# Will this change to a Trainium2 kernel pass its check?

The kernel runs 3 model parts in a row (olmo, olmoed, whisper) on the 8 cores of one Trainium2 chip. It is written with Tile and Bass and kept as a source tree under src/, which a build step joins into one file. The check builds it, runs it in the instruction-level simulator with the race detector on, and compares the outputs with a reference. The source before the change passes.

## The change

~~~diff
--- a/src/common/layout.py
+++ b/src/common/layout.py
@@ -22,7 +22,7 @@
     ],
     [
         TILE(0) + NORM,
-        [("heads", 576), ("x", 384), ("squares", 768), ("sums", 768), ("mean", 384), ("var", 384), ("inv", 384), ("hid_T", 960), ("high", 384), ("low", 384), ("nat", 512)],
+        [("heads", 576), ("x", 384), ("squares", 768), ("sums", 768), ("share", 512), ("mean", 384), ("var", 384), ("inv", 384), ("hid_T", 960), ("high", 384), ("low", 384), ("nat", 512)],
         [("even", 2560), ("odd", 2560), ("mixed", 1920)],
     ],
 ]
--- a/src/common/order.py
+++ b/src/common/order.py
@@ -15,4 +15,9 @@
 def chain(*stages):
     for stage in stages:
         yield from stage
+def warmth(arena, bank, data):
+    while True:
+        out = arena.bank(bank, [data.shape[0], data.shape[1]])
+        arena.nc.tensor.matmul(out[:], arena.consts.ident[:], data, start=True, stop=True)
+        yield 400, 0
 
--- a/src/olmo/config.py
+++ b/src/olmo/config.py
@@ -8,8 +8,8 @@
 TURN_BANKS = (4, 5)
 GAP_OUT = 4000
 GAP_FEED = 600
-GAP_SEND, GAP_SETTLE = 4000, 4000
+GAP_SEND, GAP_SETTLE = 8500, 8500
 CREDIT = 16
 CREDITS = {"own0": 9}
-SETTLE_CREDITS = {"partials": 1, "own0": 2}
+SETTLE_CREDITS = {"partials": 2, "own0": 4}
 
--- a/src/olmoed/config.py
+++ b/src/olmoed/config.py
@@ -1,11 +1,11 @@
 from src.common.heads import HeadsConfig
 EPS = 1e-5
 BANKS = {"qk0": 6, "v0": 7, "row": 7, "qT": 7, "kT": 7, "pT0": 7, "sums0": 6, "mix0": 7, "y0": 6}
-HEADS = HeadsConfig(eps=EPS, scale=0.088388348, gap=4000, gap_mix=4500, banks=BANKS)
+HEADS = HeadsConfig(eps=EPS, scale=0.088388348, gap=6500, gap_mix=4500, banks=BANKS)
 LANE_BANKS = (6, 7)
 EXPERTS = 4
 GAP_SEND = 4000
-CREDITS = {"ss": 2, "mix0": 1, "own0": 26, "partials": 0}
+CREDITS = {"ss": 3, "mix0": 2, "own0": 26, "partials": 0}
 GAP = 300
 WAIT = 2700
 
--- a/src/schedule.py
+++ b/src/schedule.py
@@ -1,6 +1,6 @@
 from src.common.arena import Arena, Lane
 from src.common.consts import ENGINES, P
-from src.common.order import chain, finish, weave
+from src.common.order import chain, finish, warmth, weave
 from src.common.rope import tables
 from src.common.stream import Stream
 from src.common.transpose import to_natural
@@ -71,10 +71,11 @@
         vec3.flip(0)
         mine = block.settle()
         nat = arena.sb("nat_2", [P, 2048])
-        finish(last.enter(mine))
-        side = weave(last.attend(), to_natural(arena, (4, 5), last.input, nat))
-        finish(side)
+        warm = warmth(arena, 5, made[0][0][:].rearrange("p h a e -> p (h a e)"))
+        weave(last.enter(mine), warm)
+        side = chain(to_natural(arena, (4,), last.input, nat), warm)
+        weave(last.attend(), side)
         nc.scalar.dma_start(out=outs[1], in_=nat[:])
-        finish(chain(last.cross(memory), last.feed(outs[2])))
+        weave(chain(last.cross(memory), last.feed(outs[2])), warm)
         arena.close()
 
--- a/src/whisper/block.py
+++ b/src/whisper/block.py
@@ -38,12 +38,12 @@
         self.input = self.send(mine)
         self.own = self.arena.sb("own_3", [P, 2, c.T], F32)
         self.nc.vector.tensor_copy(self.own[:], mine[:, :, : c.T])
-        yield 300, 2500
+        yield 300, 3000
     def attend(self):
         lane, nc, v = self.lane, self.nc, self.vec
         expect_heads(lane)
         h = layer_norm(lane, self.x, self.sums, v("g_a"), v("b_a"))
-        yield 300, 0
+        yield 300, 2400
         heads = yield from self_attention(lane, h, self.wt, {"q": v("b_q"), "k": v("b_k")}, self.bias_v, self.q_self, (0, 1, 2, 3, 7))
         y = yield from project_heads(lane, heads, self.wt["o"])
         expect_own(lane, "x_all_3", c.T)
@@ -51,12 +51,12 @@
             self.wt[k].done()
         add_own(nc, self.own, y, v("b_o"))
         self.send_own()
-        yield 1500, 2500
+        yield 1500, 3000
     def cross(self, memory):
         lane, v = self.lane, self.vec
         expect_partials(lane)
         h = layer_norm(lane, self.x, self.sums, v("g_c"), v("b_c"))
-        yield 300, 0
+        yield 300, 2400
         partial = yield from cross_attention(lane, h, self.wt["cq"], v("b_cq"), self.q_cross, memory)
         mixed = yield from merge(lane, partial)
         expect_own(lane, "x_all_3", c.T)
@@ -65,12 +65,12 @@
         self.wt["co"].done()
         add_own(self.nc, self.own, y, v("b_co"))
         self.send_own()
-        yield 2000, 2500
+        yield 2000, 3000
     def feed(self, out):
         lane, v = self.lane, self.vec
         h = layer_norm(lane, self.x, self.sums, v("g_m"), v("b_m"))
         terms = split_own(lane, self.own, v("b_down"))
-        yield 300, 0
+        yield 300, 2400
         every = yield from feed(lane, h, self.wt, v("b_up"))
         finish(lane, every, terms, out)
 
--- a/src/whisper/cross.py
+++ b/src/whisper/cross.py
@@ -9,7 +9,7 @@
     nc, T, arena = lane.nc, c.T, lane.arena
     split_queries(nc, q, heads_T(lane, 5, wq, lambda k: h[:, k, :], T), bias_q)
     wq.done()
-    yield 1800, 300
+    yield 1800, 800
     partial = arena.sb("partial.0", [T, WORDS + 2 * c.HEADS], F32)
     low = partial[:, WORDS + c.HEADS :]
     out, weights, turned = arena.bank(6, [T, c.HEADS, 64]), [], []
--- a/src/whisper/ffn.py
+++ b/src/whisper/ffn.py
@@ -24,7 +24,7 @@
             nc.tensor.matmul(a[:], hid[:, f, :], w["down"][f][:, n * 512 : n * 512 + a.shape[1]], start=f == 0, stop=f == HID - 1)
     w["down"].done()
     every = send_partials(lane, accs, mine, "rs_in_3", c.T)
-    yield 5000, 4000
+    yield 5000, 3500
     return every
 def split_own(lane, own, bias):
     nc = lane.nc
--- a/src/whisper/norm.py
+++ b/src/whisper/norm.py
@@ -19,13 +19,14 @@
     return exchange["x"][:].rearrange("p r (m t) -> p (r m) t", m=2), exchange["sums"]
 def layer_norm(lane, x, sums, gain, bias):
     nc, T, half = lane.nc, c.T, c.KT // 2
+    share = lane.sb("share", [c.OWNERS, P], F32)
+    nc.gpsimd.memset(share[:], 1.0 / c.D)
     total = lane.bank("V", [P, 2, T])
-    flat = total[:].rearrange("p i t -> p (i t)")
-    nc.tensor.matmul(flat, lane.consts.ones32[: c.OWNERS, :], sums[: c.OWNERS, :], start=True, stop=True)
+    nc.tensor.matmul(total[:].rearrange("p i t -> p (i t)"), share[:], sums[: c.OWNERS, :], start=True, stop=True)
     mean, var, inv = (lane.sb(n, [P, 1, T], F32) for n in ("mean", "var", "inv"))
-    nc.vector.tensor_scalar(mean[:, 0, :], total[:, 0, :], 1.0 / c.D, None, op0=ALU.mult)
+    nc.vector.tensor_copy(mean[:, 0, :], total[:, 0, :])
     nc.vector.tensor_tensor(var[:], mean[:], mean[:], op=ALU.mult)
-    nc.vector.scalar_tensor_tensor(var[:, 0, :], total[:, 1, :], 1.0 / c.D, var[:, 0, :], op0=ALU.mult, op1=ALU.subtract)
+    nc.vector.tensor_tensor(var[:, 0, :], total[:, 1, :], var[:, 0, :], op=ALU.subtract)
     nc.scalar.activation(inv[:], var[:], ACT.Ln, bias=lane.consts.eps(c.EPS))
     nc.scalar.activation(inv[:], inv[:], ACT.Exp, scale=-0.5)
     t, h = lane.arena.sb("ln_t", [P, c.KT, T]), lane.arena.sb("ln_h", [P, c.KT, T])
~~~

## Review

The change adds a warmth generator that issues extra matmuls into a bank, adds a tile named share to a layout, and moves several gaps and credits. The first question is how src/schedule.py orders the last block.

~~~text
$ cat -n src/schedule.py | sed -n '1,80p'
1	from src.common.arena import Arena, Lane
2	from src.common.consts import ENGINES, P
3	from src.common.order import chain, finish, weave
4	from src.common.rope import tables
5	from src.common.stream import Stream
6	from src.common.transpose import to_natural
7	from src.common.vectors import Vectors, load_all
8	from src.olmo import config as olmo_config
9	from src.olmo import plan as olmo_plan
10	from src.olmo import stages as olmo
11	from src.olmoed import config as olmoed_config
12	from src.olmoed import stages as olmoed
13	from src.whisper import block as whisper
14	from src.whisper import config as whisper_config
15	from src.whisper import memory as whisper_memory
16	from src.whisper import plan as whisper_plan
17	ORDERED = {ENGINES.PE, ENGINES.Activation, ENGINES.DVE, ENGINES.Pool, ENGINES.SP}
18	def load_rope(arena, w1, w2):
19	    raw = [arena.sb(n, [P, 3, 64]) for n in ("cos_raw", "sin_raw")]
20	    gains = arena.sb("gain_rows", [1, 2, 512])
21	    loads = []
22	    for i, (w, part) in enumerate(((w1, slice(0, 2)), (w2, slice(2, 3)))):
23	        loads += [(t[:, part, :], w[k].rearrange("(g p) e -> p g e", p=P)) for k, t in zip(("cos", "sin"), raw)]
24	        loads += [(gains[:, i, 256 * j : 256 * (j + 1)], w[k].unsqueeze(0)) for j, k in enumerate(("g_qn", "g_kn"))]
25	    load_all(arena.tc, arena.nc.scalar, loads, [*raw, gains], "rope")
26	    return lambda i: tables(arena, i, 5, gains[:, i // 2, :], *(t[:, i, :] for t in raw))
27	def run(tc, ins, outs):
28	    nc = tc.nc
29	    layers = {n: {k.removeprefix(n + "_"): v for k, v in ins.items() if k.startswith(n + "_")} for n in ("olmo", "olmoed", "whisper")}
30	    w1, w2, w3 = layers.values()
31	    with tc.manual_schedule(engines=ORDERED):
32	        arena = Arena(tc)
33	        stream, vec, vec3 = Stream(arena), Vectors(arena, 1), Vectors(arena, 2)
34	        pid = nc.vector.partition_id()
35	        x_nat = [olmo.load_x(arena, w1, 0)]
36	        table = load_rope(arena, w1, w2)
37	        lane = lambda i, banks, credits: Lane(arena, i, banks, stream, credits)
38	        weights = olmo_plan.attention_weights(stream, w1)
39	        memory = whisper_memory.Memory(arena, stream, w3, vec)
40	        blocks = olmo_plan.glu_blocks(stream, w1)
41	        block = olmoed.Block(arena, lane(0, olmoed_config.LANE_BANKS, olmoed_config.CREDITS), stream, w2, vec)
42	        stream.allow(3)
43	        x_nat.append(olmo.load_x(arena, w1, 1))
44	        for name, src in (("olmo_g_a2", w1["g_a2"]), ("olmo_g_m2", w1["g_m2"]), ("olmoed_g_a", w2["g_a"]), ("olmoed_g_m", w2["g_m"]), ("whisper_b_ck", w3["b_ck"])):
45	            vec.add(name, src)
46	        gates = arena.sb("gates", [P, olmoed_config.EXPERTS])
47	        vec.load(nc.sync, [(gates, w2["gates"]), (memory.bias, w3["b_cv"].partition_broadcast(P))])
48	        stream.allow(olmo_config.CREDIT - 3)
49	        values, made = [arena.sb(f"values_{i}", [P, 256]) for i in range(3)], []
50	        def aside():
51	            vec.flip(5)
52	            made.append(table(2))
53	            yield 300, 0
54	        first = olmo.Layer(arena, lane(0, olmo_config.LANE_BANKS, olmo_config.CREDITS), vec)
55	        side = weave(first.attend(x_nat, weights, [lambda: table(0), lambda: table(1)], values[:2], aside()), memory.fill())
56	        a, b = (olmo.TokenTile(first, g) for g in range(2))
57	        lanes = [lane(i, olmo_config.SETTLE_BANKS, c) for i, c in enumerate((olmo_config.SETTLE_CREDITS, {}))]
58	        finish(weave(a.feed(blocks, olmo_config.GAP_FEED), chain(first.attend_second(), side or ())))
59	        side = weave(chain(a.send(lanes[0]), a.settle(lanes[0])), b.feed(blocks, 0))
60	        finish(weave(block.attend(a.x, made[0], values[2:], pid), side))
61	        pause = lambda: iter([(olmoed_config.WAIT, 0)])
62	        stores = [olmo.store(arena, t, g, outs[0], (6, 7)) for g, t in enumerate((a, b))]
63	        last = whisper.Block(arena, lane(1, whisper_config.BANKS, whisper_config.CREDITS), stream, w3, vec3)
64	        last.load()
65	        side = chain(b.send(lanes[1]), pause(), b.settle(lanes[1]), *stores)
66	        finish(weave(block.experts(gates), side))
67	        whisper_plan.add_vectors(vec3, w3, whisper_plan.own_columns(nc.sync))
68	        vec3.load(nc.sync)
69	        last.prepare()
70	        finish(block.send())
71	        vec3.flip(0)
72	        mine = block.settle()
73	        nat = arena.sb("nat_2", [P, 2048])
74	        finish(last.enter(mine))
75	        side = weave(last.attend(), to_natural(arena, (4, 5), last.input, nat))
76	        finish(side)
77	        nc.scalar.dma_start(out=outs[1], in_=nat[:])
78	        finish(chain(last.cross(memory), last.feed(outs[2])))
79	        arena.close()
~~~

The diff shows share added with 512 bytes to the layout group that starts with heads. The question is which tiles lie in each region of src/common/layout.py and how the regions follow one another.

~~~text
$ cat -n src/common/layout.py | sed -n '1,80p'
1	PAGE = 4096
2	SLOT_BYTES = 8192
3	SLOTS = 16
4	FIXED = [("ident", 256), ("mask", 256), ("ones", 256), ("ones32", 512), ("ident32", 512), ("scalars", 32), ("probe", 32), ("pick_2", 32), ("pick_4", 32)]
5	FIXED += [("vec_1", 128), ("vec_2", 352), ("mem_kT", 4608), ("mem_v", 3840)]
6	FIXED += [(f"{k}_{i}", 1024) for i in range(3) for k in ("cos_table", "sin_table")]
7	FIXED += [("kT_1", 1024), ("kT_2", 512)] + [(f"values_{i}", 512) for i in range(3)] + [("own", 1024), ("own_out", 512), ("gates", 32)]
8	ROT = [("rot_0", 1024), ("rot_1", 1024), ("qT", 1024)]
9	HEADS = [("pT_0", 512), ("pT_1", 1024), ("mixT_0", 512), ("mixT_1", 512)]
10	TILE = lambda g: [(f"{n}_{g}", 512) for n in ("yg", "sq", "row")]
11	NORM = [("log", 512), ("rbc", 256), ("part0", 1024), ("part1", 1024)]
12	LANES = [
13	    [
14	        ROT + [("rope_a", 1024), ("rope_b", 1024)],
15	        ROT + [("ss_rows", 512)],
16	        ROT + HEADS + [("probs_0", 512), ("probs_1", 1024)],
17	        ROT + HEADS + [("recip_0", 1024), ("recip_1", 1024)],
18	        TILE(0) + TILE(1) + NORM,
19	        [("sq_a", 1024), ("sq_b", 1024)],
20	        [("kT", 576), ("v", 640), ("shifted", 1920), ("weights", 960), ("weightsT", 960), ("inverse", 1920)],
21	        [("cross_0", 1536), ("cross_1", 1536), ("cross_2", 1536), ("crossT_0", 1152), ("crossT_1", 1152), ("partial", 704)],
22	    ],
23	    [
24	        TILE(0) + NORM,
25	        [("heads", 576), ("x", 384), ("squares", 768), ("sums", 768), ("mean", 384), ("var", 384), ("inv", 384), ("hid_T", 960), ("high", 384), ("low", 384), ("nat", 512)],
26	        [("even", 2560), ("odd", 2560), ("mixed", 1920)],
27	    ],
28	]
29	SMALL = [
30	    [("ss_all", 512), ("rows_0", 512), ("rows_1", 512), ("ss", 32), ("factors", 32), ("scales", 32), ("top", 32), ("r", 32), ("factor", 32)],
31	    [("rows_0", 512), ("all_sums", 768), ("top", 32), ("merge_top", 96), ("merge_sum", 96), ("merge_w", 160), ("merge_s", 160), ("merge_r", 96)],
32	]
33	GLU = [("clamped", 1024), ("sig", 1024), ("pre", 1024), ("hid", 512), ("hidT_0", 512), ("hidT_1", 512)]
34	PAGES = [
35	    ["x_nat_0", "mix_all_0", "rs_out_0", "mix_all_2", "rs_out_2", "nat_2", "rs_out_3"],
36	    ["x_nat_1", "mix_all_1", "rs_out_1", "nat_0"],
37	    ["y_all_0", "rs_in_0", "h_all_2"],
38	    ["y_all_1", "rs_in_1", "nat_1"],
39	    ["y2_all_0", "rs_in_2"],
40	    ["y2_all_1", "out_all"],
41	    [["xT_1"]],
42	    [],
43	    ["hT_2", "x4T"],
44	]
45	OVER_PAGES = {
46	    1: [("mix_all_3", 4608), ("x_all_3", 3072), ("ln_t", 1920), ("ln_h", 1920), ("partials", 5440)],
47	    6: [("bias_v", 640), ("q_self", 960), ("q_cross", 960), ("own_3", 768), ("rs_in_3", 4096)],
48	    8: [("cos_raw", 384), ("sin_raw", 384), ("gain_rows", 2048), ("vec_rows_1", 256), ("vec_rows_2", 256), ("bias_cv", 640)],
49	}
50	def build_plan():
51	    plan = {}
52	    def put(entries, at, suffix=""):
53	        for name, size in entries:
54	            plan[name + suffix] = (at, size)
55	            at += -(-size // 32) * 32
56	        return at
57	    at = put(FIXED + GLU, 0)
58	    for lane, groups in enumerate(LANES):
59	        at = put(SMALL[lane], at, f".{lane}")
60	        at = max(put(group, at, f".{lane}") for group in groups)
61	    for i, names in enumerate(PAGES):
62	        end = put(OVER_PAGES.get(i, ()), at)
63	        assert end <= at + PAGE * (len(PAGES) - i)
64	        for name in names:
65	            put([(name, PAGE)] if isinstance(name, str) else [(name[0], 2 * PAGE)], at)
66	        at += PAGE
67	    return plan, at
~~~

The placement gives lane 1's second group 5888 bytes before, 6400 after, against 7040 for even, odd and mixed, so the sizes printed move no offset after lane 1's groups. Share now lies at 2496 to 3008 from the start of lane 1's groups (576, 384, 768 and 768 before it), where part0 also lies. The diff adds warmth to src/common/order.py beside chain. The question is how weave and finish end, since warmth never returns.

~~~text
$ cat -n src/common/order.py | sed -n '1,40p'
1	def weave(main, side=None):
2	    budget = 0
3	    for _, gap in main:
4	        budget += gap
5	        while side is not None and budget > 0:
6	            step = next(side, None)
7	            if step is None:
8	                side = None
9	            else:
10	                budget -= max(step[0], 150)
11	    return side
12	def finish(side):
13	    for _ in side or ():
14	        pass
15	def chain(*stages):
16	    for stage in stages:
17	        yield from stage
~~~

Weave stops pulling its side when main ends, so to_natural may stay unfinished. The schedule passes two banks to to_natural before and the change passes one. The question is how many steps to_natural yields, with what cost, and how it uses the banks.

~~~text
$ cat -n src/common/transpose.py | sed -n '1,60p'
1	from src.common.consts import BF16, P
2	def flip(arena, bank, blocks, out, copy):
3	    nc, rows, n = arena.nc, blocks[0].shape[0], blocks[0].shape[1]
4	    t = arena.bank(bank, [P, len(blocks), rows], BF16)
5	    for j, b in enumerate(blocks):
6	        nc.tensor.transpose(t[:n, j, :], b, arena.consts.ident[:rows, :rows])
7	    copy(out, t[:n])
8	def tiles_of(view, first, count):
9	    return [view[:, j * P : (j + 1) * P] for j in range(first, first + count)]
10	def to_channels(arena, banks, natural, out, tiles=16):
11	    copies = (arena.nc.scalar.copy, arena.nc.vector.tensor_copy)
12	    for i, k in enumerate(range(0, tiles, 8)):
13	        n = min(8, tiles - k)
14	        flip(arena, banks[i % len(banks)], tiles_of(natural, k, n), out[:, k : k + n, :], copies[i % 2])
15	        yield 70 * n, 0
16	def to_natural(arena, banks, xT, out, tokens=P, tiles=16):
17	    for i, k in enumerate(range(0, tiles, 8)):
18	        n = min(8, tiles - k)
19	        bank = arena.bank(banks[i % len(banks)], [P, n, P], BF16)
20	        for j in range(n):
21	            arena.nc.tensor.transpose(bank[:tokens, j, :], xT[:, k + j, :], arena.consts.ident[:])
22	        yield 70 * n, 0
23	        arena.nc.scalar.copy(out[:, k * P : (k + n) * P].rearrange("t (j p) -> t j p", j=n), bank[:tokens])
~~~

The schedule drives enter, attend, cross and feed of the last block. The question is which tiles and gaps src/whisper/block.py uses in each of them.

~~~text
$ cat -n src/whisper/block.py | sed -n '1,80p'
1	from src.common.consts import F32, P
2	from src.whisper import config as c
3	from src.whisper import plan
4	from src.whisper.cross import cross_attention, expect_partials, merge
5	from src.whisper.ffn import feed, finish, split_own
6	from src.whisper.norm import expect_own, layer_norm, send_own
7	from src.whisper.project import accumulate, add_own
8	from src.whisper.selfattn import expect_heads, project_heads, self_attention
9	class Block:
10	    def __init__(self, arena, lane, stream, w, vec):
11	        self.arena, self.lane, self.nc, self.stream, self.w = arena, lane, arena.nc, stream, w
12	        self.vec = lambda k: vec[f"whisper_{k}"]
13	    def load(self):
14	        s, w = self.stream, self.w
15	        at = plan.own_columns(self.nc.sync)
16	        self.wt = {k: s.k_tiles(w[f"w_{k}"]) for k in ("q", "k", "v")}
17	        self.wt["o"] = plan.self_out(s, w["w_o"], at)
18	        self.wt["cq"] = s.k_tiles(w["w_cq"])
19	        self.wt["co"] = plan.cross_out(s, w["w_co"], at)
20	        self.wt |= {k: s.k_tiles(w[f"w_{k}"]) for k in ("up", "down")}
21	    def prepare(self):
22	        nc = self.nc
23	        self.bias_v = self.arena.sb("bias_v", [P, c.COLS])
24	        self.q_self, self.q_cross = (self.arena.sb(n, [P, c.HEADS, c.T]) for n in ("q_self", "q_cross"))
25	        nc.sync.dma_start(out=self.bias_v[:], in_=self.w["b_v"].partition_broadcast(P))
26	        for q in (self.q_self, self.q_cross):
27	            nc.gpsimd.memset(q[:], 0.0)
28	    def send(self, x):
29	        x, self.sums = send_own(self.lane, x)
30	        self.x = x[:, : c.KT, : c.T]
31	        return x
32	    def send_own(self):
33	        x = self.lane.sb("x", [P, 2, c.T])
34	        self.nc.vector.tensor_copy(x[:], self.own[:])
35	        self.send(x)
36	    def enter(self, mine):
37	        expect_own(self.lane, "x4T", P)
38	        self.input = self.send(mine)
39	        self.own = self.arena.sb("own_3", [P, 2, c.T], F32)
40	        self.nc.vector.tensor_copy(self.own[:], mine[:, :, : c.T])
41	        yield 300, 2500
42	    def attend(self):
43	        lane, nc, v = self.lane, self.nc, self.vec
44	        expect_heads(lane)
45	        h = layer_norm(lane, self.x, self.sums, v("g_a"), v("b_a"))
46	        yield 300, 0
47	        heads = yield from self_attention(lane, h, self.wt, {"q": v("b_q"), "k": v("b_k")}, self.bias_v, self.q_self, (0, 1, 2, 3, 7))
48	        y = yield from project_heads(lane, heads, self.wt["o"])
49	        expect_own(lane, "x_all_3", c.T)
50	        for k in ("q", "k", "v"):
51	            self.wt[k].done()
52	        add_own(nc, self.own, y, v("b_o"))
53	        self.send_own()
54	        yield 1500, 2500
55	    def cross(self, memory):
56	        lane, v = self.lane, self.vec
57	        expect_partials(lane)
58	        h = layer_norm(lane, self.x, self.sums, v("g_c"), v("b_c"))
59	        yield 300, 0
60	        partial = yield from cross_attention(lane, h, self.wt["cq"], v("b_cq"), self.q_cross, memory)
61	        mixed = yield from merge(lane, partial)
62	        expect_own(lane, "x_all_3", c.T)
63	        y = lane.bank("U", [P, 2, c.T])
64	        accumulate(self.nc, y, [(self.wt["co"][k], mixed[:, k, :]) for k in range(c.KT)])
65	        self.wt["co"].done()
66	        add_own(self.nc, self.own, y, v("b_co"))
67	        self.send_own()
68	        yield 2000, 2500
69	    def feed(self, out):
70	        lane, v = self.lane, self.vec
71	        h = layer_norm(lane, self.x, self.sums, v("g_m"), v("b_m"))
72	        terms = split_own(lane, self.own, v("b_down"))
73	        yield 300, 0
74	        every = yield from feed(lane, h, self.wt, v("b_up"))
75	        finish(lane, every, terms, out)
~~~

The lines show to_natural costing 560 a step, so the 2400 gap after layer_norm in attend can pull both steps and the closing copy. The diff also moves several credits. The question is how src/common/stream.py spends those credits and where it can block.

~~~text
$ cat -n src/common/stream.py | sed -n '1,80p'
1	from collections import deque
2	from concourse import mybir
3	from src.common.layout import SLOT_BYTES, SLOTS
4	SLOT = SLOT_BYTES // 2
5	ROW = 512
6	class Weights:
7	    def __init__(self, stream, uses):
8	        self.stream, self.views, self.uses = stream, [], uses
9	    def __getitem__(self, k):
10	        while k >= len(self.views):
11	            self.stream.queue.popleft()()
12	        return self.views[k]
13	    def done(self):
14	        self.uses -= 1
15	        self.stream.pump()
16	class Stream:
17	    def __init__(self, arena):
18	        self.arena, self.nc, self.tc = arena, arena.nc, arena.tc
19	        self.next, self.owner = 0, [None] * SLOTS
20	        self.queue, self.gate, self.credit = deque(), None, 0
21	        self.loaded = [self.tc.alloc_semaphore(f"loaded{i}") for i in range(SLOTS)]
22	    def free(self):
23	        owner = self.owner[self.next % SLOTS]
24	        return owner is None or owner.uses <= 0
25	    def pump(self):
26	        while self.queue and self.credit > 0 and self.free():
27	            self.credit -= 1
28	            self.queue.popleft()()
29	    def allow(self, count, behind=None):
30	        self.credit, self.gate = count, behind
31	        self.pump()
32	    def take(self, weights):
33	        i = self.next % SLOTS
34	        self.next += 1
35	        assert self.owner[i] is None or self.owner[i].uses <= 0, f"slot {i} is taken before its last reader"
36	        self.owner[i] = weights
37	        return i, self.arena.slot(i)
38	    def load(self, weights, pieces):
39	        i, slot = self.take(weights)
40	        with self.tc.tile_critical(name=f"load{self.next}", done={(self.loaded[i], 16 * len(pieces)): [slot[:]]}) as section:
41	            for view, src in pieces:
42	                self.nc.sync.dma_start(out=view(slot), in_=src).then_inc(self.loaded[i], 16)
43	        if self.gate is not None:
44	            info = mybir.DependencyInfo(mybir.DependencyClass.Sync, mybir.DependencyReason.DATA)
45	            self.tc.add_manual_dep(section, self.gate.ins.name, info, reason="the stream pauses for an exchange")
46	            self.gate = None
47	        return slot
48	    def scratch(self, shape):
49	        out = Weights(self, 1)
50	        view = lambda t: t[:, : shape[1] * shape[2]].rearrange("p (a b) -> p a b", a=shape[1])
51	        self.queue.append(lambda: out.views.append(view(self.take(out)[1])))
52	        return out
53	    def k_tiles(self, ws, cols=None, first=0, count=None, uses=1, width=None):
54	        ws = ws if isinstance(ws, list) else [ws]
55	        count = count or ws[0].shape[0] // 128
56	        cols = cols or slice(0, width or ws[0].shape[1])
57	        width = cols.stop - cols.start
58	        total = width * len(ws)
59	        out, per_slot = Weights(self, uses), SLOT // total
60	        def start(j, n):
61	            pieces = []
62	            for i, w in enumerate(ws):
63	                for c in range(0, width, ROW if width > 2 * ROW else width):
64	                    e = min(c + ROW, width) if width > 2 * ROW else width
65	                    src = w[first + 128 * j : first + 128 * (j + n), cols.start + c : cols.start + e].rearrange("(j p) c -> p j c", p=128)
66	                    view = lambda t, a=i * width + c, b=i * width + e: t[:, : n * total].rearrange("p (j c) -> p j c", j=n)[:, :, a:b]
67	                    pieces.append((view, src))
68	            slot = self.load(out, pieces)
69	            out.views += [slot[:, k * total : (k + 1) * total] for k in range(n)]
70	        for j in range(0, count, per_slot):
71	            self.queue.append(lambda j=j: start(j, min(per_slot, count - j)))
72	        return out
~~~

The lines show pump taking a slot when it has no owner or when done has brought its owner's uses to 0, and credit merely moving that moment, in one ring order. The diff puts the warm matmuls in bank 5. The question is where src/whisper/cross.py yields while a tile in that bank is still in use.

~~~text
$ cat -n src/whisper/cross.py | sed -n '1,80p'
1	from src.common.consts import ACT, ALU, AXIS_X, BF16, CORES, F32, P
2	from src.common.exchange import ROWS
3	from src.common.transpose import flip
4	from src.whisper import config as c
5	from src.whisper.memory import TILES
6	from src.whisper.project import heads_T, split_queries
7	WORDS = c.COLS // 2
8	def cross_attention(lane, h, wq, bias_q, q, memory):
9	    nc, T, arena = lane.nc, c.T, lane.arena
10	    split_queries(nc, q, heads_T(lane, 5, wq, lambda k: h[:, k, :], T), bias_q)
11	    wq.done()
12	    yield 1800, 300
13	    partial = arena.sb("partial.0", [T, WORDS + 2 * c.HEADS], F32)
14	    low = partial[:, WORDS + c.HEADS :]
15	    out, weights, turned = arena.bank(6, [T, c.HEADS, 64]), [], []
16	    def score(j):
17	        s = arena.bank(2 * (j % 3), [T, c.FRAMES], banks=2)
18	        rows, e = (P if j < 4 else 64), arena.sb(f"cross_{j % 3}.0", [T, c.FRAMES])
19	        for r, n in ((0, 512), (512, 256)):
20	            nc.tensor.matmul(s[:, r : r + n], q[:rows, j, :], memory.kT[:rows, j // 2, r : r + n], start=True, stop=True)
21	        top = low[:, j : j + 1]
22	        nc.vector.reduce_max(top, s[:], axis=AXIS_X)
23	        nc.vector.tensor_scalar(top, top, -c.SCALE, None, op0=ALU.mult)
24	        nc.scalar.activation(e[:], s[:], ACT.Exp, bias=top, scale=c.SCALE, accum_out=partial[:, WORDS + j : WORDS + j + 1])
25	        weights.append(e)
26	    def turn(j):
27	        eT = arena.sb(f"crossT_{j % 2}.0", [P, TILES, T])
28	        blocks = [weights[j][:, r * P : (r + 1) * P] for r in range(TILES)]
29	        flip(arena, 7, blocks, eT[:], nc.scalar.copy)
30	        turned.append(eT)
31	    def value(j):
32	        for r in range(TILES):
33	            nc.tensor.matmul(out[:, j, :], turned[j][:, r, :], memory.v[:, r, j, :], start=r == 0, stop=r == TILES - 1)
34	    for j in range(3):
35	        score(j)
36	    for j in range(c.HEADS + 1):
37	        if j < c.HEADS:
38	            turn(j)
39	        if j + 3 < c.HEADS:
40	            score(j + 3)
41	        if j:
42	            value(j - 1)
43	    nc.vector.tensor_copy(partial[:, :WORDS].bitcast(BF16).rearrange("t (h e) -> t h e", h=c.HEADS), out[:])
44	    yield 5000, 0
45	    return partial
46	def expect_partials(lane):
47	    lane.line.expect({"partials": lane.arena.sb("partials", [c.T, CORES, WORDS + 2 * c.HEADS], F32)})
48	def merge(lane, partial):
49	    nc, T, arena, H = lane.nc, c.T, lane.arena, c.HEADS
50	    x = lane.line.exchange
51	    every = x["partials"]
52	    x.gather("partials", partial[:], ROWS)
53	    lane.close()
54	    yield 0, 3000
55	    pairs = every[:].rearrange("t (g b) w -> t g b w", b=2)
56	    sums, low = pairs[:, :, :, WORDS : WORDS + H], pairs[:, :, :, WORDS + H :]
57	    top, total = (lane.sb(n, [T, c.GROUPS, 1, H], F32) for n in ("merge_top", "merge_sum"))
58	    w = lane.sb("merge_w", [T, c.GROUPS, 2, H], F32)
59	    wide = lambda t: t[:].to_broadcast([T, c.GROUPS, 2, H])
60	    nc.vector.tensor_tensor(top[:, :, 0, :], low[:, :, 0, :], low[:, :, 1, :], op=ALU.min)
61	    nc.vector.tensor_tensor(w[:], wide(top), low, op=ALU.subtract)
62	    nc.scalar.activation(w[:], w[:], ACT.Exp)
63	    scaled = lane.sb("merge_s", [T, c.GROUPS, 2, H], F32)
64	    nc.vector.tensor_tensor(scaled[:], w[:], sums, op=ALU.mult)
65	    nc.vector.tensor_tensor(total[:, :, 0, :], scaled[:, :, 0, :], scaled[:, :, 1, :], op=ALU.add)
66	    nc.vector.reciprocal(total[:], total[:])
67	    ratio = lane.sb("merge_r", [T, c.GROUPS, 2, H])
68	    nc.vector.tensor_tensor(ratio[:], w[:], wide(total), op=ALU.mult)
69	    shape, halves = [T, c.GROUPS, H, 64], []
70	    for b, name in enumerate(("even.1", "odd.1")):
71	        half = arena.sb(name, shape)
72	        o = pairs[:, :, b, :WORDS].bitcast(BF16).rearrange("t g (h e) -> t g h e", h=H)
73	        for g in range(c.GROUPS):
74	            nc.vector.tensor_tensor(half[:, g], o[:, g], ratio[:, g, b, :].unsqueeze(2).to_broadcast([T, H, 64]), op=ALU.mult)
75	        halves.append(half[:].rearrange("t g h e -> t (g h e)"))
76	    mixed = arena.sb("mixed.1", [P, c.KT, T])
77	    for i, copy in enumerate((nc.scalar.copy, nc.vector.tensor_copy)):
78	        bank = arena.bank((4, 5)[i], [P, c.KT // 2, T])
79	        for k in range(c.KT // 2):
80	            j = i * c.KT // 2 + k
~~~

Cross attention takes two banks at 2*(j%3), bank 5 among them. The last block drives self_attention with banks 0, 1, 2, 3 and 7. The question is how src/whisper/selfattn.py uses those banks.

~~~text
$ cat -n src/whisper/selfattn.py | sed -n '1,75p'
1	from src.common.consts import ACT, ALU, AXIS_X, CORES, F32, P
2	from src.common.exchange import ROWS
3	from src.common.transpose import flip
4	from src.whisper import config as c
5	from src.whisper.project import accumulate, heads_T, split_queries
6	def self_attention(lane, h, w, bias, bias_v, q, banks):
7	    nc, T, arena, k = lane.nc, c.T, lane.arena, lane.consts
8	    x = lambda j: h[:, j, :]
9	    split_queries(nc, q, heads_T(lane, banks[0], w["q"], x, T), bias["q"])
10	    keys = heads_T(lane, banks[1], w["k"], x, T)
11	    kT, v = lane0(arena, "kT", [P, 3, T]), lane0(arena, "v", [T, c.COLS])
12	    nc.vector.tensor_tensor(kT[:, :2, :], keys[:, :2, :], bias["k"][:, :2].unsqueeze(2).to_broadcast([P, 2, T]), op=ALU.add)
13	    nc.vector.tensor_scalar(kT[:64, 2, :], keys[:64, 2, :], bias["k"][:64, 2:3], None, op0=ALU.add)
14	    values = arena.bank(banks[2], [T, c.COLS])
15	    for j in range(c.KT):
16	        nc.tensor.matmul(values[:], x(j), w["v"][j], start=j == 0, stop=j == c.KT - 1)
17	    nc.vector.tensor_tensor(v[:], values[:], bias_v[:T], op=ALU.add)
18	    yield 5000, 500
19	    s = arena.bank(banks[3], [T, c.HEADS, T])
20	    for j in range(c.HEADS):
21	        rows = P if j < 4 else 64
22	        nc.tensor.matmul(s[:, j, :], k.ident[:T, :T], k.mask[:T, :T], start=True, stop=False)
23	        nc.tensor.matmul(s[:, j, :], q[:rows, j, :], kT[:rows, j // 2, :], start=False, stop=True)
24	    top, shifted, e = lane.sb("top", [T, c.HEADS], F32), lane0(arena, "shifted", [T, c.HEADS, T], F32), lane0(arena, "weights", [T, c.HEADS, T])
25	    nc.vector.reduce_max(top[:], s[:], axis=AXIS_X)
26	    nc.vector.tensor_tensor(shifted[:], s[:], top[:].unsqueeze(2).to_broadcast([T, c.HEADS, T]), op=ALU.subtract)
27	    nc.scalar.activation(e[:], shifted[:], ACT.Exp, scale=c.SCALE)
28	    yield 700, 1800
29	    eT = lane0(arena, "weightsT", [T, c.HEADS, T])
30	    flip(arena, banks[4], [e[:, j, :] for j in range(c.HEADS)], eT[:], nc.scalar.copy)
31	    yield 300, 500
32	    sums, mix = arena.bank(banks[0], [P, c.HEADS, T]), arena.bank(banks[1], [P, c.HEADS, T])
33	    nc.tensor.matmul(sums[:].rearrange("p h t -> p (h t)"), k.ones[:T, :], eT[:].rearrange("p h t -> p (h t)"), start=True, stop=True)
34	    for j in range(c.HEADS):
35	        a, m = c.PARTS[j // 2]
36	        nc.tensor.matmul(mix[:m, j, :], v[:, a : a + m], eT[:, j, :], start=True, stop=True)
37	    inverse, heads = lane0(arena, "inverse", [P, c.HEADS, T], F32), lane.sb("heads", [P, 3, T])
38	    nc.gpsimd.memset(heads[64:, 2, :], 0.0)
39	    nc.scalar.activation(inverse[:], sums[:], ACT.Ln)
40	    nc.scalar.activation(inverse[:], inverse[:], ACT.Exp, scale=-1.0)
41	    for rows, which, n in ((slice(0, 64), slice(0, 5, 2), 3), (slice(64, 128), slice(1, 4, 2), 2)):
42	        nc.vector.tensor_tensor(heads[rows, :n, :], mix[rows, which, :], inverse[rows, which, :], op=ALU.mult)
43	    return heads
44	def expect_heads(lane):
45	    lane.line.expect({"heads": lane.arena.sb("mix_all_3", [P, CORES, 3 * c.T])})
46	def lane0(arena, name, shape, dtype=None):
47	    return arena.sb(f"{name}.0", shape, dtype) if dtype else arena.sb(f"{name}.0", shape)
48	def project_heads(lane, heads, wo):
49	    T = c.T
50	    x = lane.line.exchange
51	    every = x["heads"]
52	    x.gather("heads", heads[:].rearrange("p i t -> p (i t)"), ROWS)
53	    lane.close()
54	    yield 500, 3000
55	    steps = [(wo[0][:n, i, g], every[:n, 2 * g, i * T : (i + 1) * T]) for g in range(c.GROUPS) for i, (_, n) in enumerate(c.PARTS)]
56	    y = lane.bank("U", [P, 2, T])
57	    accumulate(lane.nc, y, steps)
58	    wo.done()
59	    return y
~~~

The last phase weaves warm matmuls into feed. The question is whether src/whisper/ffn.py keeps banks 0, 1, 2 and 4 open at its yields and where bank 5 comes in.

~~~text
$ cat -n src/whisper/ffn.py | sed -n '1,60p'
1	from src.common.consts import ACT, ALU, CORES, P
2	from src.common.exchange import ROWS
3	from src.common.reduce import send_partials
4	from src.whisper import config as c
5	HID = 5
6	def hidden(lane, h, w, bias):
7	    nc, out = lane.nc, lane.arena.bank(4, [P, HID, c.T])
8	    for f in range(HID):
9	        for k in range(c.KT):
10	            nc.tensor.matmul(out[:, f, :], w[k][:, f * P : (f + 1) * P], h[:, k, :], start=k == 0, stop=k == c.KT - 1)
11	    w.done()
12	    hid = lane.sb("hid_T", [P, HID, c.T])
13	    for f in range(HID):
14	        nc.scalar.activation(hid[:, f, :], out[:, f, :], ACT.Gelu_apprx_tanh, bias=bias[:, f : f + 1])
15	    return hid
16	def feed(lane, h, w, bias):
17	    nc, arena = lane.nc, lane.arena
18	    mine = arena.sb("rs_out_3", [P, CORES, 256])
19	    nc.gpsimd.memset(mine[: c.T, c.OWNERS :, :], 0.0)
20	    hid = hidden(lane, h, w["up"], bias)
21	    accs = [arena.bank(n, [c.T, width]) for n, width in enumerate((512, 512, 256))]
22	    for f in range(HID):
23	        for n, a in enumerate(accs):
24	            nc.tensor.matmul(a[:], hid[:, f, :], w["down"][f][:, n * 512 : n * 512 + a.shape[1]], start=f == 0, stop=f == HID - 1)
25	    w["down"].done()
26	    every = send_partials(lane, accs, mine, "rs_in_3", c.T)
27	    yield 5000, 4000
28	    return every
29	def split_own(lane, own, bias):
30	    nc = lane.nc
31	    high, low = (lane.sb(n, [P, 2, c.T]) for n in ("high", "low"))
32	    for m in range(2):
33	        nc.vector.tensor_scalar(own[:, m, :], own[:, m, :], bias[:, m : m + 1], None, op0=ALU.add)
34	    nc.vector.tensor_copy(high[:], own[:])
35	    nc.vector.tensor_tensor(low[:], own[:], high[:], op=ALU.subtract)
36	    return high, low
37	def finish(lane, every, terms, out):
38	    nc, T, ident = lane.nc, c.T, lane.consts.ident
39	    x = lane.line.expect({"out": lane.arena.sb("out_all", [T, CORES, 256])})
40	    y = lane.bank("U", [T, 256])
41	    for r in range(CORES):
42	        nc.tensor.matmul(y[:], ident[:T, :T], every[:T, r, :], start=r == 0, stop=False)
43	    for m in range(2):
44	        for i, t in enumerate(terms):
45	            nc.tensor.matmul(y[:, m * P : (m + 1) * P], t[:, m, :], ident[:], start=False, stop=m == i == 1)
46	    nat = lane.sb("nat", [T, 256])
47	    nc.vector.tensor_copy(nat[:], y[:])
48	    x.gather("out", nat[:], ROWS)
49	    lane.close()
50	    nc.sync.dma_start(out=out, in_=x["out"][:, : c.OWNERS, :].rearrange("t r c -> t (r c)"))
~~~

The warm matmul reads made[0][0], a table made by rope.tables. The question is its shape in src/common/rope.py.

~~~text
$ cat -n src/common/rope.py | sed -n '1,40p'
1	from src.common.consts import ALU, P
2	def tables(arena, i, bank, gains, cos, sin):
3	    nc, shape = arena.nc, [P, 4, 2, 64]
4	    c, s = (arena.sb(f"{k}_table_{i}", shape) for k in ("cos", "sin"))
5	    g = arena.bank(bank, shape)
6	    nc.tensor.matmul(g[:].rearrange("p h a e -> p (h a e)"), arena.consts.ones[:1, :], gains, start=True, stop=True)
7	    nc.vector.tensor_tensor(c[:], g[:], cos.unsqueeze(1).unsqueeze(1).to_broadcast(shape), op=ALU.mult)
8	    for a, sign in enumerate((-1.0, 1.0)):
9	        wide = sin.unsqueeze(1).to_broadcast([P, 4, 64])
10	        nc.vector.scalar_tensor_tensor(s[:, :, a, :], g[:, :, 1 - a, :], sign, wide, op0=ALU.mult, op1=ALU.mult)
11	    return c, s
12	def rotate(lane, x, cos, sin, tile):
13	    nc, shape = lane.nc, [P, 4, 2, 64]
14	    a, b, out = (lane.sb(t, shape) for t in ("rope_a", "rope_b", f"rot_{tile}"))
15	    x = x.rearrange("p (h a e) -> p h a e", h=4, a=2)
16	    nc.vector.tensor_tensor(a[:], x, cos[:], op=ALU.mult)
17	    for i in range(2):
18	        nc.vector.tensor_tensor(b[:, :, i, :], x[:, :, 1 - i, :], sin[:, :, i, :], op=ALU.mult)
19	    nc.vector.tensor_tensor(out[:], a[:], b[:], op=ALU.add)
20	    return out[:].rearrange("p h a e -> p h (a e)")
~~~

Those lines show bank 5 dropped before each yield of cross, attend and feed, and cos_table_2 as [128, 4, 2, 64] with 512 columns per row. Warm output in bank 5 is not read by warmth and its tile is replaced by the next bank tile. The question is what docs say on releasing a tile, on tiles at a fixed offset and on tiles that nobody reads.

~~~text
$ grep -rnE 'offset=|never read|unread|same bytes|released (when|once|by)|manual_schedule' docs
(library or docs, not printed)
~~~

The docs grep pointed to 02-tile.md lines 48 to 65 for offsets; line 48 says that Tile holds back the first write of a hand-placed tile until any tile that was written there before has been used for the last time. The question is whether that covers a tile written but not read.

~~~text
$ cat -n docs/trainium-docs/programming-models/02-tile.md | sed -n '44,68p'
(library or docs, not printed)
~~~

By that line, share against part0.1, even.1 and odd.1 likely is ordered. The nat_2 hazard closes on the lines read, and so does bank 5 in the last block as far as the numbered banks go, while those behind U and V were not read; the library's placement waits rest on its documentation. The question left is whether the changed kernel passes the check.

## Verdict

1. The change adds matmuls into bank 5, a tile share, larger credits and gaps that grow except in src/whisper/ffn.py.
2. nat_2: finish(side) used to complete to_natural if weave left it unfinished. Now the first gap of attend, 2400, pulls 560 and 560 (transpose.py 22), and the next pull emits the last copy before warmth's 400. With that, the nat_2 hazard is closed.
3. Bank 5: self attention uses 0, 1, 2, 3 and 7, feed 4, 0, 1 and 2; cross.py finishes with bank 5 before its yields at 12 and 44, and merge has none after 54. By line 48 of the page on Tile, the first write of such a bank tile is held back until its predecessors on that bank have been used for the last time. The warm input cos_table_2 has its own fixed place.
4. share lies at 2496 to 3008 in its group; the group grows from 5888 to 6400, under 7040, so offsets after lane 1's groups stay. It overlaps part0.1, even and odd, and line 48 covers them.
5. Mean and E[x squared] now come scaled from the matmul; the formula is the same, so rounding alone likely differs.
6. Credits: pump still needs a slot with no owner or with owner.uses <= 0, and the ring order is unchanged, so a larger credit by itself lets loads be emitted earlier, still after the owner's done.
7. Gaps pull more of b.feed; the olmo settle banks were not read, so that stays open, as does the library's handling of an unread PSUM tile. The heaviest risk, an unfinished nat_2, does not fire.

Forecast: passes.

## The check

~~~text
tile_stack_olmo_olmoed_whisper.py: 30 modules, 1332 lines
Relative error of output 0 in the simulator: 5.906e-03
Relative error of output 1 in the simulator: 6.335e-03
Relative error of output 2 in the simulator: 7.388e-03
1 passed
~~~

## What the pass rests on

The check passed, with relative errors up to 7.388e-03 on three outputs. It does not show why. Since finish(side) is gone, nat_2 rests on to_natural standing ahead of the endless warmth in the chain. The question is what the check reports when warmth stands first.

In src/schedule.py the changed line chains to_natural before warm, and warmth loops for ever. weave stops pulling its side when attend ends, with no finish after it. With to_natural first, the gaps of attend, 2400 first, reach both groups of transposes and both copies into nat_2 before the DMA to outs[1]. With warm first, chain never leaves warmth, so no copy to nat_2 is emitted and the DMA on the scalar queue reads a tile without a writer. The kernel should fail as a bad read of unwritten SBUF.

~~~diff
--- a/src/schedule.py
+++ b/src/schedule.py
@@ -73,7 +73,7 @@
         nat = arena.sb("nat_2", [P, 2048])
         warm = warmth(arena, 5, made[0][0][:].rearrange("p h a e -> p (h a e)"))
         weave(last.enter(mine), warm)
-        side = chain(to_natural(arena, (4,), last.input, nat), warm)
+        side = chain(warm, to_natural(arena, (4,), last.input, nat))
         weave(last.attend(), side)
         nc.scalar.dma_start(out=outs[1], in_=nat[:])
         weave(chain(last.cross(memory), last.feed(outs[2])), warm)
~~~

Bad read: the DMA of nat_2 to outs[1] should find bytes not written through nat_2, likely reported in the simulator as uninitialized or conflicting with an earlier tile of page 0, or likely refused at the build as a read without a writer.

~~~text
tile_stack_olmo_olmoed_whisper.py: 30 modules, 1332 lines
E   AssertionError: Releasing unallocated Tile BassTileRelease(name='I-4012', opcode='TileRelease', engine=EngineType.SP, debug=OpDebugInfo(op_name=None, tensorizer_id=None, filename='test_sim_stack_olmo_olmoed_whisper.py', lineno=865, bass_funcname='test_tile_stack_olmo_olmoed_whisper', kernel_name='test_tile_stack_olmo_olmoed_whisper:timed_kernel', ant_traceback='  File "test_sim_stack_olmo_olmoed_whisper.py", line 1161, in test_tile_stack_olmo_olmoed_whisper\n    _rtest()\n  File "test_sim_stack_olmo_olmoed_whisper.py", line 865, in test_tile_stack_olmo_olmoed_whisper\n    with tile.TileContext(nc) as tc:\n  File "concourse/tile.py", line 1739, in __exit__\n    super().__exit__(*args)\n', ant_layer='timed_kernel', ant_annotation=None), ins=(), outs=(), descendants=None, sync_info=SyncInfo(on_wait=[], on_update=[]), bass_sim_breakpoint=False, bass_priority=0, bass_only_on_cores=None, bass_expected_issue_ns=None, bass_issue_order_token=None, bass_scheduled_tick=N
1 failed
~~~

## Why

In src/schedule.py the changed kernel no longer calls finish(side), so nat_2 depends on to_natural standing before the endless warmth in the chain. The 2400 gap in attend covers its two steps of 560, and the next pull emits the last copy. The run with warmth first, where neither copy into nat_2 is emitted, failed. Its message as printed names no tile, and the runs do not isolate the 2400 gap, bank 5, share or the credits. The failure printed is an AssertionError, "Releasing unallocated Tile", on a TileRelease instruction, raised as the TileContext exits. In these runs, the kernels that emitted both copies into nat_2 before its DMA passed, and the one that emitted neither failed.

Read before the verdict: src/schedule.py:1-80, src/common/layout.py:1-80, src/common/order.py:1-40, src/common/transpose.py:1-60, src/whisper/block.py:1-80, src/common/stream.py:1-80, src/whisper/cross.py:1-80, src/whisper/selfattn.py:1-75, src/whisper/ffn.py:1-60, src/common/rope.py:1-40, docs/trainium-docs/programming-models/02-tile.md:44-68.
